# Will this change to a Trainium2 kernel pass its check?

The kernel runs 3 model parts in a row (persimmon, moonl, qwen317) on the 8 cores of one Trainium2 chip. It is written with Tile and Bass and kept as a source tree under src/, which a build step joins into one file. The check builds it, runs it in the instruction-level simulator with the race detector on, and compares the outputs with a reference. The source before the change passes.

## The change

~~~diff
--- a/src/common/consts.py
+++ b/src/common/consts.py
@@ -22,10 +22,12 @@
         for name, n in vectors:
             small(ctx, self.raw[:, self.at[name] : self.at[name] + n], ctx.ins[name].rearrange("(p k) -> p k", p=P), queue)
         return lambda: ctx.nc.vector.tensor_copy(self.vec[:, first : first + count], self.raw[:, first : first + count])
+    def log_and_exp(self, ctx):
+        ctx.nc.scalar.preload_act_table_set("natural_log_exp_and_others")
     def first(self, ctx):
         nc = ctx.nc
         self.widen_first = self._load(ctx, FIRST, "gpsimd")
-        nc.scalar.preload_act_table_set("natural_log_exp_and_others")
+        self.log_and_exp(ctx)
         nc.gpsimd.memset(self.ident[:], 1.0)
         nc.gpsimd.affine_select(self.ident[:], self.ident[:], pattern=[[-1, P]], compare_op=ALU.is_equal,
                                 fill=0.0, base=0, channel_multiplier=1)
--- a/src/common/types.py
+++ b/src/common/types.py
@@ -4,6 +4,7 @@
 ACT = mybir.ActivationFunctionType
 ALU = mybir.AluOpType
 AX = mybir.AxisListType
+ENGINES = {mybir.EngineType.PE, mybir.EngineType.Activation, mybir.EngineType.DVE}
 CORES = 8
 GROUP = [list(range(CORES))]
 P = 128
--- a/src/moonl/down.py
+++ b/src/moonl/down.py
@@ -1,7 +1,7 @@
 from src.common.arena import Banks
 from src.common.exchange import Exchange
 from src.common.pipeline import Pipeline
-from src.common.types import ALU, BF, F32, OWN, P
+from src.common.types import ALU, BF, ENGINES, F32, OWN, P
 from src.moonl import config as c
 ORDER = (4, 0, 1, 2, 3)
 def tile(ctx, plan, i, pipe, ring):
@@ -29,19 +29,23 @@
         ctx.nc.vector.tensor_tensor(plan.y[lo:hi, a : a + 512], y[lo:hi, :], plan.x3[lo:hi, a : a + 512], ALU.add)
         if done:
             done(a // 512)
-def run(ctx, plan, done, take):
+def run(ctx, plan, squares, normed, send):
     plan.arrived = {i: ctx.tile("m_arrived", [P, c.WIDTH], BF) for i in ORDER}
     plan.y = ctx.tile("m_y1", [c.MY_TOKENS, c.WIDTH], BF)
     pipe, ring, sums = Pipeline(ctx, "m_down"), Banks(ctx, "m_down", range(6)), Banks(ctx, "m_sum", [6, 7])
-    def send(ex, i, part):
+    def scatter(ex, i, part):
         ex.scatter(plan.arrived[i][:], part[:], "R (S j) f -> S (R j) f", j=OWN)
-    with Exchange(ctx, [plan.arrived[ORDER[0]][:]], "m_first") as ex:
-        send(ex, ORDER[0], tile(ctx, plan, ORDER[0], pipe, ring))
-    parts = [tile(ctx, plan, i, pipe, ring) for i in ORDER[1:3]]
-    collect(ctx, plan, ORDER[:1], sums, done)
-    take()
-    with Exchange(ctx, [plan.arrived[i][:] for i in ORDER[1:]], "m_down") as ex:
-        for n, i in enumerate(ORDER[1:]):
-            send(ex, i, parts[n] if n < 2 else tile(ctx, plan, i, pipe, ring))
-    collect(ctx, plan, ORDER[1:], sums)
+    first, *rest = ORDER
+    with ctx.tc.manual_schedule(engines=ENGINES):
+        with Exchange(ctx, [plan.arrived[first][:]], "m_first") as ex:
+            scatter(ex, first, tile(ctx, plan, first, pipe, ring))
+        parts = [tile(ctx, plan, rest[0], pipe, ring)]
+        collect(ctx, plan, [first], sums, squares)
+        normed()
+        parts.append(tile(ctx, plan, rest[1], pipe, ring))
+        send()
+        with Exchange(ctx, [plan.arrived[i][:] for i in rest], "m_down") as ex:
+            for n, i in enumerate(rest):
+                scatter(ex, i, parts[n] if n < 2 else tile(ctx, plan, i, pipe, ring))
+    collect(ctx, plan, rest, sums)
 
--- a/src/persimmon/down.py
+++ b/src/persimmon/down.py
@@ -1,8 +1,7 @@
-from concourse import mybir
 from src.common.arena import Banks
 from src.common.exchange import Exchange
 from src.common.pipeline import Pipeline
-from src.common.types import ALU, BF, CORES, F32, OWN, P
+from src.common.types import ALU, BF, CORES, ENGINES, F32, OWN, P
 from src.persimmon import config as c
 CHUNKS = c.WIDTH // 512
 HALVES = ((0, 1, 2, 3), (4, 5))
@@ -33,7 +32,7 @@
         if a >= 0:
             collect(ctx, plan, a, sums)
             done(a)
-    with Exchange(ctx, [t[:] for t in plan.arrived], "down") as ex, ctx.tc.manual_schedule(engines={mybir.EngineType.PE}):
+    with Exchange(ctx, [t[:] for t in plan.arrived], "down") as ex, ctx.tc.manual_schedule(engines=ENGINES):
         for a in range(CHUNKS):
             part = ctx.tile("part", [P, c.TILES, 512], BF)
             section(ctx, plan, a, HALVES[0], part, pipe, ring)
--- a/src/qwen317/take.py
+++ b/src/qwen317/take.py
@@ -8,15 +8,17 @@
         plan.sums = ctx.tile("q_sums", [P, 8], F32)
     sq = ctx.tile("q_sq", [P, 512], BF)
     ctx.nc.scalar.activation(sq[OWN, :], y1[OWN, 512 * a : 512 * a + 512], ACT.Square, accum_out=plan.sums[OWN, a : a + 1])
-def send(ctx, plan, y1):
+def normed(ctx, plan, y1):
     nc, s = ctx.nc, plan.sums
     nc.vector.scalar_tensor_tensor(s[OWN, 3:4], s[OWN, 0:1], 2.0, s[OWN, 1:2], ALU.mult, ALU.add)
     nc.vector.tensor_tensor(s[OWN, 4:5], s[OWN, 3:4], s[OWN, 2:3], ALU.add)
     norms.inverse_root(ctx, s[OWN, 5:6], s[OWN, 4:5], c.EPS, 1.0 / c.WIDTH, OWN)
-    n = ctx.tile("q_n", [P, c.WIDTH], BF)
+    n = plan.n = ctx.tile("q_n", [P, c.WIDTH], BF)
     nc.vector.tensor_scalar_mul(n[OWN, : c.BEFORE], y1[OWN, :], s[OWN, 5:6])
     nc.vector.tensor_copy(n[OWN, c.BEFORE :], n[OWN, : c.WIDTH - c.BEFORE])
-    spread, ps = n[OWN, :].rearrange("t (p k) -> t k p", k=c.KT), Banks(ctx, "q_hT", [7]).next([P, c.KT, c.BATCH], BF)
+def send(ctx, plan):
+    nc = ctx.nc
+    spread, ps = plan.n[OWN, :].rearrange("t (p k) -> t k p", k=c.KT), Banks(ctx, "q_hT", [7]).next([P, c.KT, c.BATCH], BF)
     for k in range(c.KT):
         nc.tensor.transpose(ps[:, k, :], spread[:, k, :], ctx.const.ident[OWN, OWN])
     own, plan.hT = ctx.tile("q_hT_own", [P, c.KT * c.BATCH], BF), ctx.tile("q_hT", [P, CORES, c.KT * c.BATCH], BF)
--- a/src/schedule.py
+++ b/src/schedule.py
@@ -73,7 +73,7 @@
     m_oproj.run(ctx, plan)
     ctx.stage()
     ring = Banks(ctx, "kT", [2, 3])
-    for quarter in range(4):
+    for quarter in (0, 1):
         q_loads.turn_keys(ctx, after, quarter, keys[quarter], ring)
     q_loads.gain(ctx, after, plan.hg_arrived)
     ctx.stream.hold(plan.hg_arrived)
@@ -81,7 +81,11 @@
     m_up.run(ctx, plan)
     exchange.publish(ctx, 0, plan.y0[:], p.TILES, plan.hg_arrived)
     ctx.stage()
-    m_down.run(ctx, plan, lambda a: take.squares(ctx, after, plan.y, a), lambda: take.send(ctx, after, plan.y))
+    ctx.const.log_and_exp(ctx)
+    m_down.run(ctx, plan, lambda a: take.squares(ctx, after, plan.y, a), lambda: take.normed(ctx, after, plan.y),
+               lambda: take.send(ctx, after))
+    for quarter in (2, 3):
+        q_loads.turn_keys(ctx, after, quarter, keys[quarter], ring)
 def qwen(ctx, before, plan):
     out.begin(ctx, plan, before.y)
     take.copies(ctx, plan)
~~~

## Review

The diff puts the moonl down work, except its last collect, under a manual schedule and delays two key quarters. The question for src/schedule.py is which tiles and stages surround the moved calls.

~~~text
$ cat -n src/schedule.py | sed -n '1,80p'
1	from src.common import exchange
2	from src.common.arena import Banks
3	from src.moonl import attention as m_attention
4	from src.moonl import config as m
5	from src.moonl import down as m_down
6	from src.moonl import latent
7	from src.moonl import loads as m_loads
8	from src.moonl import oproj as m_oproj
9	from src.moonl import query
10	from src.moonl import up as m_up
11	from src.moonl.plan import Plan as Moonl
12	from src.persimmon import attention, down, heads, ln1, ln2, loads, oproj, up
13	from src.persimmon import config as p
14	from src.persimmon.plan import Plan as Persimmon
15	from src.qwen317 import attention as q_attention
16	from src.qwen317 import heads as q_heads
17	from src.qwen317 import loads as q_loads
18	from src.qwen317 import out, take
19	from src.qwen317.plan import Plan as Qwen
20	def persimmon(ctx, plan, after):
21	    loads.x(ctx, plan, (0,))
22	    loads.qkv(ctx, plan)
23	    own = loads.own_rows(ctx, plan)
24	    ctx.stream.hold(own)
25	    loads.x(ctx, plan, (1, 2, 3, 4, 5))
26	    ctx.const.first(ctx)
27	    loads.biases(ctx, plan)
28	    heads.load_tables(ctx, plan, own)
29	    ctx.const.rest(ctx)
30	    attention.run(ctx, plan, oproj.begin(ctx, plan))
31	    loads.up(ctx, plan)
32	    loads.down(ctx, plan)
33	    ctx.stage()
34	    ctx.const.blocks(ctx)
35	    oproj.run(ctx, plan)
36	    ln2.run(ctx, plan)
37	    ctx.stream.hold(plan.hg_arrived)
38	    m_loads.q(ctx, after)
39	    up.run(ctx, plan)
40	    m_loads.lift(ctx, after)
41	    ctx.stage()
42	    m_loads.tables(ctx, after)
43	    q_loads.masks(ctx, later := Qwen())
44	    q_loads.tables(ctx, later)
45	    finish = down.run(ctx, plan, lambda a: moonl_begins(ctx, plan, after, a), lambda a: load_ahead(ctx, plan, after, a))
46	    ctx.stage()
47	    return finish, later
48	def load_ahead(ctx, before, plan, a):
49	    if a:
50	        ctx.stream.hold(before.sent[a])
51	        m_loads.o(ctx, plan, a - 1)
52	    if a == 1:
53	        m_loads.turn_lift(ctx, plan)
54	def moonl_begins(ctx, before, plan, a):
55	    plan.y0 = before.y
56	    if a < latent.CHUNKS:
57	        latent.squares(ctx, plan, a)
58	    if a == latent.CHUNKS - 1:
59	        latent.norm(ctx, plan)
60	def moonl(ctx, plan, after, finish_before):
61	    latent.turn_own(ctx, plan)
62	    latent.project(ctx, plan)
63	    query.run(ctx, plan)
64	    finish_before()
65	    ctx.stream.hold(plan.lat_arrived)
66	    keys = [q_loads.keys(ctx, quarter) for quarter in range(4)]
67	    m_loads.mlp(ctx, plan)
68	    q_loads.weights(ctx, after)
69	    latent.turn_all(ctx, plan)
70	    m_attention.run(ctx, plan)
71	    m_attention.lift(ctx, plan)
72	    ctx.stage()
73	    m_oproj.run(ctx, plan)
74	    ctx.stage()
75	    ring = Banks(ctx, "kT", [2, 3])
76	    for quarter in range(4):
77	        q_loads.turn_keys(ctx, after, quarter, keys[quarter], ring)
78	    q_loads.gain(ctx, after, plan.hg_arrived)
79	    ctx.stream.hold(plan.hg_arrived)
80	    q_loads.values(ctx, after)
~~~

Lines 66 to 77 of src/schedule.py showed four key tiles turned through a ring of banks 2 and 3 before m_up.run. The moved key quarters use the ring named kT. The question for src/common/arena.py is how Banks places a bank and what tells Tile that two tiles share it.

~~~text
$ cat -n src/common/arena.py | sed -n '1,80p'
1	from contextlib import ExitStack
2	from src.common.places import PLACES, SBUF_KB
3	KB = 1024
4	BANK = 2 * KB
5	SIZE = {"bfloat16": 2, "float32": 4}
6	class Arena:
7	    def __init__(self, tc):
8	        self.stack, self.count, self.turns = ExitStack(), 0, {}
9	        self.sb = self.stack.enter_context(tc.sbuf_pool(name="arena", bufs=1))
10	        self.ps = self.stack.enter_context(tc.psum_pool(name="banks", bufs=1))
11	    def _tag(self, name):
12	        self.count += 1
13	        return f"{name}_{self.count}"
14	    def tile(self, name, shape, dtype):
15	        size, *slots = PLACES[name]
16	        turn = self.turns[name] = self.turns.get(name, -1) + 1
17	        offset, need = int(slots[turn % len(slots)] * KB), SIZE[dtype.name]
18	        for n in shape[1:]:
19	            need *= n
20	        assert need <= size * KB and offset + need <= SBUF_KB * KB and offset % 32 == 0, (name, need, size, offset)
21	        return self.sb.tile(shape, dtype, name=name, tag=self._tag(name), offset=offset)
22	    def bank(self, name, shape, dtype, bank):
23	        return self.ps.tile(shape, dtype, name=name, tag=self._tag(name), offset=bank * BANK)
24	    def close(self):
25	        self.stack.close()
26	class Banks:
27	    def __init__(self, ctx, name, banks):
28	        self.mem, self.name, self.banks, self.turn = ctx.mem, name, list(banks), 0
29	    def next(self, shape, dtype):
30	        bank = self.banks[self.turn % len(self.banks)]
31	        self.turn += 1
32	        return self.mem.bank(self.name, shape, dtype, bank)
~~~

Line 15 of src/common/arena.py takes slots from PLACES, and line 23 places a bank at its number times 2 KB. The next question is where PLACES puts the keys, m_arrived, q_sums, q_sq and q_n.

~~~text
$ cat -n src/common/places.py | sed -n '1,80p'
1	SBUF_KB = 207.5
2	W, A = 16.5, 145.0
3	def _const(byte, size):
4	    return (size / 1024, byte / 1024)
5	CONST = {
6	    "ident": _const(0, 256), "mask": _const(256, 256), "ones": _const(512, 256), "pick": _const(768, 32),
7	    "vec": _const(800, 480), "eps": (32 / 1024, 1280 / 1024, 1312 / 1024), "own16": _const(1344, 32), "own": _const(1376, 192),
8	    "source": _const(9248, 64), "vec_rows": _const(1632, 256), "vec_raw": _const(1888, 256), "pick_i": _const(2848, 1152),
9	    "stats": (160 / 1024, *((2144 + 160 * i) / 1024 for i in range(4))),
10	    "rows": _const(4000, 4096),
11	    "x_own": _const(8096, 4096),
12	    "q_raw": _const(8096, 1024), "own_row": _const(9120, 64), "head": _const(9184, 32), "head_block": _const(9216, 32),
13	    "table": _const(12192, 3072), "swing": _const(15264, 1536),
14	    "m_turn_k": _const(12192, 512), "m_turn_q": _const(12704, 512), "m_cs": _const(13216, 256),
15	    "q_table": _const(13472, 2048), "of_batch": _const(15520, 1024),
16	}
17	PERSIMMON = {
18	    "w_qkv_in": (24, W + 24), "w_qkv": (24, W),
19	    "w_o": (16, *(W + 24 + 16 * a for a in range(4))),
20	    "w_up": (16, *(W + 88.5 + 16 * m for m in range(2))),
21	    "w_down": (8, W, W + 8, W + 16, W + 120.5),
22	    "h": (24, A), "b_qkv": (1.5, A + 59.5), "bias": (1.5, W + 124.5), "moments": (1 / 32, A + 56.5), "first_moments": (1 / 32, A + 56.625), "all_moments": (1 / 16, A + 56.75), "b_col": (1, A + 57),
23	    "x": (4, *(W + 88.5 + 4 * i for i in range(6))), "n1": (4, *(W + 112.5 + 4 * i for i in range(3))),
24	    "qT": (6, A + 24), "kT": (3, A + 30), "v": (3, A + 33), "sq": (2, A + 36), "qn": (2, A + 38, A + 40), "turned": (1, A + 42, A + 43),
25	    "tmp": (2, A + 44), "p": (1.5, A + 47, A + 48.5, A + 50), "pT": (1.5, A + 51.5, A + 53, A + 54.5),
26	    "one": (1 / 32, *(A + 56 + i / 32 for i in range(16))), "mix_out": (3, A + 56.5), "mix_in": (3, A + 59.5),
27	    "cs": (0.5, A + 46), "gains": (0.5, A + 46.5),
28	    "x1": (8, A + 24), "n2": (4, A + 32), "h2": (3, A + 36), "h2_all": (9, A, A + 3, A + 9, A + 15),
29	    "hid": (12, A + 39), "relu": (1.5, A + 51, A + 52.5, A + 54), "y0": (4, A + 51),
30	    "part": (6, A + 56, A + 32), "arrived": (6, *(A + 6 * a for a in range(4))),
31	}
32	MOONL = {
33	    "m_w_q": (54, W + 24), "m_w_kv": (10.5, W + 78),
34	    "m_w_lift": (18, W + 88.5), "m_w_kT": (9, W + 106.5),
35	    "m_w_o": (12, W, W + 12, A + 39),
36	    "m_w_gu": (24, W + 24), "m_w_down": (12, W + 48),
37	    "m_n1": (3, W + 115.5), "m_h": (2, W + 118.5), "m_lat_own": (1, W + 120.5), "m_lat": (5, A), "m_latT": (5, A + 5),
38	    "m_qT": (2, A + 10), "m_rot": (1.5, A + 12), "m_t1": (3, A + 13.5), "m_t2": (3, W + 121.5), "m_rotT": (1, W + 124.5),
39	    "m_qL": (5.75, A + 32), "m_p": (1.25, A + 56, A + 57.25, A + 58.5), "m_pT": (2, A + 18, A + 20), "m_mixL": (5.75, A + 24),
40	    "m_mixT": (2, A + 30), "m_one": (1 / 32, *(A + 55 + i / 32 for i in range(16))), "m_sq": (1, A + 38),
41	    "m_x3": (6, A + 32), "m_n3": (3, A + 39), "m_h3": (2, A + 42), "m_h3_all": (7.5, W + 88.5, W + 91, W + 96),
42	    "m_hid": (5, A + 44), "m_th": (1.25, A + 10, A + 11.25), "m_gate": (1.25, A + 12.5, A + 13.75),
43	    "m_part": (3, A + 55, A + 58), "m_arrived": (3, A, A + 3, A + 6, A + 16, A + 19), "m_y1": (3, W + 116),
44	}
45	QWEN = {
46	    "k_past": (4, W + 106.5, W + 110.5, W + 84, A + 10), "v_past": (16, W),
47	    "q_kT": (8, W + 16, A + 24), "q_w_qkv": (16, W + 60), "q_w_o": (8, W + 76),
48	    "q_sums": (1 / 32, A + 61), "q_sq": (1, A + 22.5), "q_n": (4, W + 119), "q_hT_own": (0.5, W + 123), "q_hT": (4, W + 24),
49	    "q_h": (4, W + 31), "q_part": (1, W + 35), "q_arrived": (8, W + 36), "q_y2": (1, W + 44), "q_one": (0.125, W + 45),
50	    "q_qk": (1, W + 45.125), "q_u": (1, W + 46.125), "q_t": (1, W + 47.125), "q_sq2": (1, W + 48.125), "q_qkv": (0.75, W + 49.125),
51	    "q_qm": (1, W + 50), "q_p": (1, W + 51), "q_pT": (1, W + 52), "q_dot": (0.5, W + 53), "q_fresh": (0.0625, W + 53.5),
52	    "q_mix": (0.125, W + 53.625),
53	}
54	PLACES = CONST | PERSIMMON | MOONL | QWEN
~~~

The question for src/qwen317/loads.py is what turn_keys, keys, gain and values write, and in which tiles.

~~~text
$ cat -n src/qwen317/loads.py | sed -n '1,80p'
1	import concourse.bass as bass
2	from src.common import evac, order
3	from src.common.arena import Banks
4	from src.common.stream import small
5	from src.common.types import ALU, BF, F32, OWN, P
6	from src.qwen317 import config as c
7	def weights(ctx, plan):
8	    plan.w_qkv = ctx.tile("q_w_qkv", [P, c.KT, 512], BF)
9	    plan.w_o = ctx.tile("q_w_o", [P, c.HEADS_A_KEY, c.WIDTH], BF)
10	    ctx.stream.load(plan.w_qkv, *((plan.w_qkv[:, :, lo:hi], ctx.ins[f"qwen317_w_{name}"].rearrange("(p k) c -> p k c", p=P))
11	                                  for name, lo, hi in (("q", 0, 256), ("k", 256, 384), ("v", 384, 512))))
12	    ctx.stream.rows(plan.w_o, ctx.ins["qwen317_w_o"], order="(k p) c -> p k c")
13	def cache(ctx, name):
14	    return ctx.ins[f"qwen317_{name}_past"].rearrange("b h (p s) e -> p b (h s) e", s=c.ST)
15	def values(ctx, plan):
16	    plan.v_past = ctx.tile("v_past", [P, c.BATCH, c.ST, c.HEAD], BF)
17	    ctx.stream.load(plan.v_past, *((plan.v_past[:, b : b + 8], cache(ctx, "v")[:, b : b + 8]) for b in (0, 8)))
18	def keys(ctx, quarter):
19	    k_past = ctx.tile("k_past", [P, 4, c.ST, c.HEAD], BF)
20	    ctx.stream.load(k_past, (k_past[:], cache(ctx, "k")[:, 4 * quarter : 4 * quarter + 4]))
21	    return k_past
22	def turn_keys(ctx, plan, quarter, k_past, ring):
23	    if quarter == 0:
24	        plan.kT = [ctx.tile("q_kT", [P, 8, c.PAST], BF) for _ in range(2)]
25	    for b in range(0, 4, 2):
26	        ps = ring.next([P, 2, c.PAST], BF)
27	        for a in range(2):
28	            for s in range(c.ST):
29	                ctx.nc.tensor.transpose(ps[:, a, 128 * s : 128 * s + 128], k_past[:, b + a, s, :], ctx.const.ident[:])
30	        at = 4 * (quarter % 2) + b
31	        evac.copy(ctx, plan.kT[quarter // 2][:, at : at + 2, :], ps[:])
32	def masks(ctx, plan):
33	    g = ctx.nc.gpsimd
34	    plan.of_batch, plan.source = ctx.tile("of_batch", [P, c.BATCH, c.PAIR], BF), ctx.tile("source", [P, c.PAIR], BF)
35	    plan.own_row, plan.head = ctx.tile("own_row", [P, c.PAIR], BF), ctx.tile("head", [P, 2], F32)
36	    def where(tile, pattern, base, row, op=ALU.is_equal, fill=0.0):
37	        g.affine_select(tile, tile, pattern=pattern, compare_op=op, fill=fill, base=base, channel_multiplier=row)
38	    g.memset(plan.of_batch[:], 1.0)
39	    for d in range(c.HEADS_A_KEY):
40	        where(plan.of_batch[:, :, 16 * d : 16 * d + 16], [[1, 16], [-1, 16]], 0, 0)
41	    g.memset(plan.source[:], 0.0)
42	    pid, rows = ctx.nc.sync.partition_id(), slice(OWN * c.SOURCE, OWN * c.SOURCE + OWN)
43	    small(ctx, plan.source[64:80, :OWN], ctx.const.ident[rows, bass.ds(pid * OWN, OWN)], "sync")
44	    g.memset(plan.own_row[:], 0.0)
45	    by_four = plan.own_row[:].rearrange("p (d e f) -> p d e f", d=2, f=4)
46	    for n in range(c.GROUPS):
47	        where(by_four[:, :, :, n], [[-16, 2], [-4, 4]], -33 * n, 1, ALU.not_equal, 1.0)
48	    g.memset(plan.head[:], 0.0)
49	    for n in range(c.ROWS // 16):
50	        block = ctx.tile("head_block", [P, 1], F32)
51	        g.memset(block[:], 1.0)
52	        where(block[:], [[0, 1]], -16 * n, 1, ALU.is_ge)
53	        where(block[:], [[0, 1]], 16 * n + 15, -1, ALU.is_ge)
54	        g.tensor_tensor(plan.head[:, n % 2 : n % 2 + 1], plan.head[:, n % 2 : n % 2 + 1], block[:], ALU.add)
55	def tables(ctx, plan):
56	    nc = ctx.nc
57	    plan.table = ctx.tile("q_table", [c.ROWS, 2, 2, c.HEAD], F32)
58	    raw = ctx.tile("q_raw", [c.ROWS, 4, c.HEAD], BF)
59	    for n, name in enumerate(("cos", "sin")):
60	        for half in range(2):
61	            small(ctx, raw[:, n, 64 * half : 64 * half + 64], ctx.ins[f"qwen317_{name}"].broadcast_to([c.ROWS, 64]), "gpsimd")
62	    for n, name in enumerate(("g_qn", "g_kn")):
63	        small(ctx, raw[:, 2 + n, :], ctx.ins[f"qwen317_{name}"].unsqueeze(0).broadcast_to([c.ROWS, c.HEAD]), "gpsimd")
64	    for n, factor in enumerate((c.SCALE, 1.0)):
65	        nc.vector.scalar_tensor_tensor(plan.table[:, n, 0, :], raw[:, 0, :], factor, raw[:, 2 + n, :], ALU.mult, ALU.mult)
66	        for half in range(2):
67	            lo, other = 64 * half, 64 - 64 * half
68	            nc.vector.scalar_tensor_tensor(plan.table[:, n, 1, lo : lo + 64], raw[:, 1, lo : lo + 64], factor * (2 * half - 1),
69	                                           raw[:, 2 + n, other : other + 64], ALU.mult, ALU.mult)
70	def gain(ctx, plan, behind):
71	    for k in range(c.KT):
72	        mul = ctx.nc.vector.tensor_scalar_mul(plan.w_qkv[:, k, :], plan.w_qkv[:, k, :], ctx.const.col("qwen317_g_a", k))
73	        order.after(ctx, mul, behind, "DVE takes the norm before ahead of this")
~~~

PLACES puts the fourth k_past slot at A+10 with 4 KB, over m_th at A+10 and A+11.25 and over m_gate at A+12.5 and A+13.75. Also open are the manual order of PE, Activation and DVE and the log and exp table load. Which lines of src/ allocate or use m_th, m_gate and k_past?

~~~text
$ grep -rnE 'm_th|m_gate|k_past|manual_schedule|preload_act|def stage|tile_release|release\(' src
src/qwen317/config.py:14:    "qwen317_k_past": (None, EIGHT, None, None), "qwen317_v_past": (None, EIGHT, None, None), "qwen317_w_o": (EIGHT, None),
src/qwen317/loads.py:19:    k_past = ctx.tile("k_past", [P, 4, c.ST, c.HEAD], BF)
src/qwen317/loads.py:20:    ctx.stream.load(k_past, (k_past[:], cache(ctx, "k")[:, 4 * quarter : 4 * quarter + 4]))
src/qwen317/loads.py:21:    return k_past
src/qwen317/loads.py:22:def turn_keys(ctx, plan, quarter, k_past, ring):
src/qwen317/loads.py:29:                ctx.nc.tensor.transpose(ps[:, a, 128 * s : 128 * s + 128], k_past[:, b + a, s, :], ctx.const.ident[:])
src/moonl/up.py:11:    ths, gates = ([ctx.tile(name, [P, 4, n], F32) for _ in range(SLOTS)] for name in ("m_th", "m_gate"))
src/moonl/attention.py:43:    with ctx.tc.manual_schedule(engines={mybir.EngineType.PE}):
src/common/ctx.py:12:    def stage(self):
src/common/consts.py:28:        nc.scalar.preload_act_table_set("natural_log_exp_and_others")
src/common/places.py:42:    "m_hid": (5, A + 44), "m_th": (1.25, A + 10, A + 11.25), "m_gate": (1.25, A + 12.5, A + 13.75),
src/common/places.py:46:    "k_past": (4, W + 106.5, W + 110.5, W + 84, A + 10), "v_past": (16, W),
src/persimmon/down.py:36:    with Exchange(ctx, [t[:] for t in plan.arrived], "down") as ex, ctx.tc.manual_schedule(engines={mybir.EngineType.PE}):
src/persimmon/attention.py:50:    with ctx.tc.manual_schedule(engines={mybir.EngineType.PE}):
~~~

Line 11 of src/moonl/up.py allocates m_th and m_gate. The question is on which engines src/moonl/up.py writes and reads its tiles, and in what order.

~~~text
$ cat -n src/moonl/up.py | sed -n '1,80p'
1	from src.common.arena import Banks
2	from src.common.pipeline import Pipeline
3	from src.common.types import ACT, ALU, BF, CORES, F32, OWN, P
4	from src.moonl import config as c
5	RING, SLOTS = 6, 2
6	def run(ctx, plan):
7	    nc, n = ctx.nc, c.MY_TOKENS
8	    plan.hid = ctx.tile("m_hid", [P, c.HT, c.TILES, CORES, OWN], BF)
9	    ring = Banks(ctx, "m_gu", range(2, 2 + RING))
10	    banks = [ring.next([P, 4, n], F32) for _ in range(RING)]
11	    ths, gates = ([ctx.tile(name, [P, 4, n], F32) for _ in range(SLOTS)] for name in ("m_th", "m_gate"))
12	    with Pipeline(ctx, "m_up", ("full", "act", "mid", "dve")).section() as s:
13	        begun = 0
14	        for m in range(c.HT):
15	            ys = {}
16	            for half in range(2):
17	                for part in range(2):
18	                    s.wait("tensor", "dve", (begun - RING) // 2 + 1)
19	                    ys[half, part] = banks[begun % RING]
20	                    begun += 1
21	            step = 1 if m == 0 else len(plan.hg)
22	            for first in range(0, len(plan.hg), step):
23	                for (half, part), y in ys.items():
24	                    for lo, hi, h in plan.hg[first : first + step]:
25	                        h4 = h[:].rearrange("p r (k t) -> p r k t", t=n)
26	                        for k in range(lo, hi):
27	                            last = nc.tensor.matmul(y[:], plan.w_gu[:, part, k, 128 * m : 128 * m + 128],
28	                                                    h4[:, 4 * half : 4 * half + 4, k - lo, :], start=k == 0, stop=k == c.KT - 1)
29	                    if hi == c.KT:
30	                        full = s.add("full", last)
31	                        _finish(ctx, plan, s, m, half, part, y, full, ths, gates)
32	        s.finish([plan.w_gu, *(h for _, _, h in plan.hg)], "full")
33	        s.finish([plan.hid, *banks, *ths, *gates], "dve")
34	def _finish(ctx, plan, s, m, half, part, y, full, ths, gates):
35	    nc, pair = ctx.nc, s.count["dve"]
36	    th, gate = ths[pair % SLOTS], gates[pair % SLOTS]
37	    if part == 0:
38	        s.wait("act", "full", full)
39	        s.wait("act", "dve", pair - SLOTS + 1)
40	        s.wait("dve", "act", s.add("act", nc.scalar.activation(th[:], y[:], ACT.Tanh, scale=0.5)))
41	        s.add("mid", nc.vector.scalar_tensor_tensor(gate[:], th[:], 1.0, y[:], ALU.add, ALU.mult))
42	        return
43	    out = plan.hid[:, m, :, 4 * half : 4 * half + 4, :].rearrange("p i r j -> p r i j")
44	    g4, u4 = (t.rearrange("p r (i j) -> p r i j", j=OWN) for t in (gate[:], y[:]))
45	    s.wait("dve", "full", full)
46	    s.wait("dve", "mid", s.count["mid"])
47	    for a in range(4):
48	        last = nc.vector.tensor_tensor(out[:, a], g4[:, a], u4[:, a], ALU.mult)
49	    s.add("dve", last)
~~~

src/moonl/up.py lines 40 and 41 write m_th on Activation and m_gate on DVE; m_up.run precedes the delayed reads. Line 12 of src/common/ctx.py defines stage. The question there is whether stage is a barrier or only a priority step, as it stands between m_up.run and m_down.run.

~~~text
$ cat -n src/common/ctx.py | sed -n '1,40p'
1	from src.common.arena import Arena
2	from src.common.consts import Consts
3	from src.common.stream import Stream
4	class Ctx:
5	    def __init__(self, tc, ins, outs):
6	        self.tc, self.nc = tc, tc.nc
7	        self.ins, self.outs = {k: v[:] for k, v in ins.items()}, [v[:] for v in outs]
8	        self.mem, self.stream, self.flip = Arena(tc), Stream(self), 0
9	        self.const = Consts(self)
10	    def tile(self, name, shape, dtype):
11	        return self.mem.tile(name, shape, dtype)
12	    def stage(self):
13	        self.tc.no_sync_barrier()
14	    def turn(self):
15	        self.flip ^= 1
16	        return self.flip
~~~

src/common/ctx.py line 13 shows stage is tc.no_sync_barrier, so it is not a plain priority step. The pool gives tiles fixed offsets under distinct tags. The question is which docs page or lines describe the offset form, manual_schedule and no_sync_barrier.

~~~text
$ grep -rnE 'no_sync_barrier|pool\.tile\(.*offset|manual_schedule' docs
(library or docs, not printed)
~~~

The grep pointed to docs/trainium-docs/programming-models/02-tile.md, line 48 on hand-placed tiles. What happens when the older of two overlapping tiles is accessed after the newer one was written?

~~~text
$ cat -n docs/trainium-docs/programming-models/02-tile.md | sed -n '44,76p'
(library or docs, not printed)
~~~

02-tile.md says of tiles placed with offset= that the first write waits for the last use of tiles written earlier on its bytes. The stage calls in moonl() of src/schedule.py, at lines 72 and 74 and between m_up.run and m_down.run, are no_sync_barrier. The question for lib/concourse is where it is defined or described.

~~~text
$ grep -rnE no_sync_barrier lib/concourse
(library or docs, not printed)
~~~

The question for src/common/stream.py is how k_past is loaded.

~~~text
$ cat -n src/common/stream.py | sed -n '1,60p'
1	from concourse import mybir
2	from src.common.types import P
3	RING = 10
4	_SYNC = mybir.DependencyInfo(mybir.DependencyClass.Sync, mybir.DependencyReason.DATA)
5	class Stream:
6	    def __init__(self, ctx):
7	        self.ctx, self.behind, self.count = ctx, None, 0
8	        self.ring = [ctx.tc.alloc_semaphore(f"stream_{n}") for n in range(RING)]
9	    def hold(self, wait):
10	        self.behind = wait
11	    def load(self, tile, *pieces):
12	        tc, sem = self.ctx.tc, self.ring[self.count % RING]
13	        self.count += 1
14	        with tc.tile_critical(name=f"load_{self.count}", done={(sem, 16 * len(pieces)): [tile]}) as section:
15	            for out, in_ in pieces:
16	                self.ctx.nc.sync.dma_start(out=out, in_=in_).then_inc(sem, 16)
17	        if self.behind is not None:
18	            tc.add_manual_dep(section, self.behind.ins.name, _SYNC, reason="the exchange has the DMA engines")
19	    def rows(self, tile, weight, step=None, order="(p k) c -> p k c", view=None):
20	        source, view = weight.rearrange(order, p=P), tile if view is None else view
21	        count = source.shape[1]
22	        step = step or count
23	        self.load(tile, *((view[:, k : k + step, :], source[:, k : k + step, :]) for k in range(0, count, step)))
24	def small(ctx, out, in_, queue="scalar"):
25	    return getattr(ctx.nc, queue).dma_start(out=out, in_=in_)
~~~

src/common/stream.py lines 14 to 16 load k_past in an SP critical section. The grep on lib/concourse pointed to tile_rust.pyi lines 823 and 824. Does no_sync_barrier keep later-written code from being scheduled ahead?

~~~text
$ cat -n lib/concourse/tile_rust.pyi | sed -n '812,826p'
(library or docs, not printed)
~~~

tile_rust.pyi says that no_sync_barrier orders, on each engine and with no waits added, the instructions traced earlier in the same basic block before the later ones. A later strict barrier takes this away for a loop, branch or block() behind that strict barrier, and a call inside a tile_critical body has no effect. The question is whether the build finds the cycle.

## Verdict

1. The change moves turn_keys for quarters 2 and 3 from before m_up.run to after m_down.run, behind the ctx.stage() between m_up.run and m_down.run, which is a no_sync_barrier (src/common/ctx.py line 13).
2. PLACES gives quarter 3 the slot A+10 of 4 KB, A+10 to A+14. m_th lies at A+10 and A+11.25, and m_gate at A+12.5 and A+13.75. Before, the transposes of src/qwen317/loads.py line 29 were the last use of k_past and stood ahead of m_up.
3. The m_up section writes m_th and m_gate (src/moonl/up.py lines 40 and 41). The k_past load is traced ahead of the stages at lines 72 and 74. For tiles placed with offset=, Tile lets the first write wait for the last use of tiles written earlier on its bytes, so m_up waits for the transposes of quarter 3.
4. The barrier keeps m_up ahead of these transposes on every engine, and they stand behind m_down. This is a cycle; the build likely stops with a detected deadlock.
5. Quarter 2 at W+84 to W+88 meets no tile of m_up or m_down in PLACES: m_h3_all starts at W+88.5.
6. Open: the table preload, the bank 7 handover, and the manual order of Activation and DVE in both down files. The norms code was not read. These weigh less than the cycle.

Forecast: deadlock.

## The check

~~~text
tile_stack_persimmon_moonl_qwen317.py: 43 modules, 1531 lines
E   concourse.bass_interp.DeadlockException: Deadlock detected!
E   Tile m_gate_3356 (needed by I-4956, InstRemoteWaitInc from src/common/pipeline.py:15) is waiting for a slot of tag 'm_gate_492' of pool 'arena' (bufs=1); live tiles on the bytes of that tag's free slots: k_past_2813.
E   Tile m_th_3355 (needed by I-4955, InstRemoteWaitInc from src/common/pipeline.py:15) is waiting for a slot of tag 'm_th_491' of pool 'arena' (bufs=1); live tiles on the bytes of that tag's free slots: k_past_2813.
E   Tile m_th_3354 (needed by I-4954, InstRemoteWaitInc from src/common/pipeline.py:15) is waiting for a slot of tag 'm_th_490' of pool 'arena' (bufs=1); live tiles on the bytes of that tag's free slots: k_past_2813.
E   Tile m_gate_3357 (needed by I-4957, InstRemoteWaitInc from src/common/pipeline.py:15) is waiting for a slot of tag 'm_gate_493' of pool 'arena' (bufs=1); live tiles on the bytes of that tag's free slots: k_past_2813.
E   If tiles on the same bytes must be live at the same time, give one of them other bytes, for example with offset= or a larger ring window.
Core 0 deadlocked waiting for tile slot m_gate_3356 (space=SB, bytes=163840, tag=Some("m_gate_492_arena_95")) in I-4956
Core 0 deadlocked waiting for tile slot m_th_3355 (space=SB, bytes=163840, tag=Some("m_th_491_arena_95")) in I-4955
Core 0 deadlocked waiting for tile slot m_th_3354 (space=SB, bytes=163840, tag=Some("m_th_490_arena_95")) in I-4954
Core 0 deadlocked waiting for tile slot m_gate_3357 (space=SB, bytes=163840, tag=Some("m_gate_493_arena_95")) in I-4957
(cores stuck: [0]; every core's waits and its program are in check.log)
1 failed
~~~

## Finding the cause

The check answered yes: the scheduler stops with m_th and m_gate waiting for bytes of k_past_2813. src/common/places.py lines 33 to 52 show W+103.5 to W+106, A+14 to A+15.25 and A+49 to A+50.25 unused by later tiles. Do slots there end the cycle?

src/common/places.py line 46 puts the fourth k_past at A+10 to A+14; line 42 puts m_th at A+10 and A+11.25 and m_gate at A+12.5 and A+13.75. The loop `for quarter in (2, 3)` after m_down.run in src/schedule.py is now the last use of that k_past. It stands behind ctx.stage(), whose no_sync_barrier keeps m_up ahead. So m_up waits for the transposes and they for m_up. The old loop over four quarters ran ahead of m_up and released the tile. The cure leaves quarter 3 late and gives m_th and m_gate other bytes, which earlier tiles have left by then.

~~~diff
--- a/src/common/places.py
+++ b/src/common/places.py
@@ -39,7 +39,7 @@
     "m_qL": (5.75, A + 32), "m_p": (1.25, A + 56, A + 57.25, A + 58.5), "m_pT": (2, A + 18, A + 20), "m_mixL": (5.75, A + 24),
     "m_mixT": (2, A + 30), "m_one": (1 / 32, *(A + 55 + i / 32 for i in range(16))), "m_sq": (1, A + 38),
     "m_x3": (6, A + 32), "m_n3": (3, A + 39), "m_h3": (2, A + 42), "m_h3_all": (7.5, W + 88.5, W + 91, W + 96),
-    "m_hid": (5, A + 44), "m_th": (1.25, A + 10, A + 11.25), "m_gate": (1.25, A + 12.5, A + 13.75),
+    "m_hid": (5, A + 44), "m_th": (1.25, W + 103.5, W + 104.75), "m_gate": (1.25, A + 14, A + 49),
     "m_part": (3, A + 55, A + 58), "m_arrived": (3, A, A + 3, A + 6, A + 16, A + 19), "m_y1": (3, W + 116),
 }
 QWEN = {
~~~

The build likely gets past m_up, since the slots at W+103.5, W+104.75, A+14 and A+49 overlap no tile of PLACES still in use then, and the kernel likely passes. The manual order of Activation and DVE in both down files remains the least examined risk.

~~~text
tile_stack_persimmon_moonl_qwen317.py: 43 modules, 1531 lines
Relative error of output 0 in the simulator: 3.826e-03
Relative error of output 1 in the simulator: 5.262e-03
Relative error of output 2 in the simulator: 5.652e-03
1 passed
~~~

## Why

The build stopped in Tile's scheduler: m_th and m_gate waited for slots whose bytes k_past_2813 held. In src/common/places.py the fourth k_past lay at A+10 to A+14, overlapping both slots of m_th and both of m_gate. The change moved quarter 3's transposes, the last use of that tile, behind m_up.run, the ctx.stage() after it and m_down.run. Moving only m_th and m_gate to other bytes made the check pass, with the late quarters kept. The runs do not isolate the part of ctx.stage(). The build failed where the fourth k_past shared bytes with m_th and m_gate and was still to be read behind m_up and the stage; the source before the change passed with that read ahead of m_up, and the last version with separate bytes.

Read before the verdict: src/schedule.py:1-80, src/common/arena.py:1-80, src/common/places.py:1-80, src/qwen317/loads.py:1-80, src/moonl/up.py:1-80, src/common/ctx.py:1-40, docs/trainium-docs/programming-models/02-tile.md:44-76, src/common/stream.py:1-60, lib/concourse/tile_rust.pyi:812-826.
